# Will this change to a Trainium2 kernel pass its check?

The kernel runs 3 model parts in a row (internlm, longf, tinymoe) on the 8 cores of one Trainium2 chip. It is written with Tile and Bass and kept as a source tree under src/, which a build step joins into one file. The check builds it, runs it in the instruction-level simulator with the race detector on, and compares the outputs with a reference. The source before the change passes.

## The change

~~~diff
--- a/src/longf/finish.py
+++ b/src/longf/finish.py
@@ -4,7 +4,8 @@
 from src.longf.config import HEADS, MATES
 def ready_pool(k):
     g, s = k.nc.gpsimd, k.s
-    g.wait_ge(s.x4s, SIXTEEN * 3 * MATES)
+    g.wait_ge(s.x4s, SIXTEEN * MATES)
+    g.wait_ge(s.x4bs, SIXTEEN * 2 * MATES)
     for arm in g.switch_core_id(n=IDS):
         for peer in order(0) if rank(arm) == 0 else ():
             signal(g, arm, peer, s.y1c, s.y1cs)
--- a/src/longf/parts.py
+++ b/src/longf/parts.py
@@ -17,7 +17,7 @@
         for peer in order(me)[::2]:
             rows = slice(64 * (peer % 2), 64 * (peer % 2) + 64)
             for h in range(2 if peer % MATES // 2 == tile else 0):
-                send(g, to_near(arm, peer), t.got2[64 * h : 64 * h + 64, me % MATES], t.part2[rows, tile, HALF * h : HALF * h + HALF], s.x4b, s.x4s)
+                send(g, to_near(arm, peer), t.got2[64 * h : 64 * h + 64, me % MATES], t.part2[rows, tile, HALF * h : HALF * h + HALF], s.x4b, s.x4bs)
 def add_dve(k):
     dve, t, zz = k.nc.vector, k.t, k.s.zz
     dve.wait_ge(k.s.x4b, SIXTEEN * 2 * MATES)
--- a/src/longf/plan.py
+++ b/src/longf/plan.py
@@ -1,8 +1,9 @@
 from src.common import stream
 from src.common.arena import C, R1, R2
+from src.common.routes import SIXTEEN
 from src.common.types import BF, F32
 from src.internlm.config import LOADS as BEFORE
-from src.longf.config import BIG_DOWN, BIG_O, BIG_UP, HALF, LOAD_QKV
+from src.longf.config import BIG_DOWN, BIG_O, BIG_UP, HALF, HEADS, LOAD_QKV
 PLACES = {
     "q": (R2, (128, 2, 256), BF), "kk": (R2 + 1024, (128, 2, 384), BF), "vv": (R2 + 2560, (128, 3, 192), BF),
     "lx": (R2 + 3712, (128, 2, 2, 3, 128), BF), "lown": (R2 + 8320, (128, 2, 3, 64), BF), "lmix": (R2 + 9088, (64, 3, 256), BF),
@@ -17,7 +18,7 @@
 }
 LOCAL = "bb lk lq ld la lo st pr rs ct xb xf xt xv up ge dn dc dd zz yb".split()
 REMOTE = ["x2r0", "x2r1", "x2o", "x2h", "x3r", "x4r", "x4b", "y1c", "y1r"]
-SENT = ["x2s", "x2hs", "x3s", "x4s", "y1cs", "y1s"]
+SENT = ["x2s", "x2hs", "x3s", "x4s", "x4bs", "y1cs", "y1s"]
 def load_heads(k):
     by_chunk = lambda n: k.ins["longf_" + n].rearrange("(h p c) n -> p h c n", h=2, c=3)
     loads = [(dst.rearrange("p (h c) n -> p h c n", h=2), by_chunk(n)) for dst, n in ((k.t.wq2, "w_q"), (k.t.wk2, "w_k"), (k.t.wv2, "w_v"))]
@@ -43,5 +44,5 @@
 def load_up(k):
     load_big(k, BIG_UP, k.t.wu, "w_up", [(k.s.lk, 2), (k.s.lq, 2)])
 def load_down(k):
-    load_big(k, BIG_DOWN, k.t.wd, "w_down", [(k.s.lo, 1)])
+    load_big(k, BIG_DOWN, k.t.wd, "w_down", [(k.s.x3s, SIXTEEN * 4 * HEADS)])
 
--- a/src/schedule.py
+++ b/src/schedule.py
@@ -53,6 +53,7 @@
     attend.mix_pe(k, 7)
     attend.turn_pe(k, 8)
     attend.turn_pe(k, 9)
+    warm.pe(k, 3, 3)
     attend.mix_pe(k, 8)
     attend.mix_pe(k, 9)
     output.begin_pe(k, 0)
@@ -77,9 +78,9 @@
         attend.turned_act(k, u)
         attend.turned_act(k, u + 1)
     attend.exp_act(k, 6)
+    heads.act(k, 4)
+    project.value_act(k, 4)
     attend.exp_act(k, 7)
-    project.value_act(k, 4)
-    heads.act(k, 4)
     attend.turned_act(k, 6)
     attend.turned_act(k, 7)
     attend.exp_act(k, 8)
@@ -217,7 +218,7 @@
     scatter.pool(k)
 def mlp_sp(k):
     lplan.load_down(k)
-    mplan.load_pieces(k, 2, 5)
+    mplan.load_pieces(k, 2, 7)
     enter.sent_sp(k)
 def mlp_pe(k):
     gates.pe(k)
@@ -275,7 +276,7 @@
     parts.pool(k, 1)
     enter.pool(k)
 def experts_sp(k):
-    mplan.load_pieces(k, 5, 15)
+    mplan.load_pieces(k, 7, 15)
 def experts_pe(k):
     for e in range(5):
         experts.pe(k, "gate", e)
--- a/src/tinymoe/plan.py
+++ b/src/tinymoe/plan.py
@@ -1,7 +1,9 @@
 from src.common import stream
 from src.common.arena import R1, R2, R4, SLOTS
+from src.common.routes import SIXTEEN
 from src.common.types import BF, F32
 from src.internlm.config import TILES
+from src.longf.config import HEADS, MATES
 from src.tinymoe.config import BIG_PIECES, CHUNKS, LOAD_GATES, PIECES, WIDTH
 PLACES = {
     "h": (R1 + 41600, (128, 3, 12, 32), BF), "y2": (R2 + 28288, (96, 1536), BF), "part": (R2 + 3712, (96, 1536), F32),
@@ -14,19 +16,21 @@
 LOCAL = "gp gq rq xs hp hw mg mu sl sb hd dw yy pd pa su".split()
 REMOTE = ["x5r", "x6r", "x7r"]
 SENT = ["x5s", "x6s", "x7s"]
-EARLY = 5
+EARLY = 7
 def room(k, j):
     s = k.s
     if j == 0:
         return [(s.tx, 2 * TILES), (s.sq, 3 * TILES), (s.acc, TILES)]
     if j == 1:
         return [(s.lk, 2), (s.lq, 2)]
-    if j < 4:
-        return [(s.oo, 3), (s.up, 1)]
-    if j == 4:
-        return [(s.zz, 1)]
+    if j == 2:
+        return [(s.x3s, SIXTEEN * 4 * HEADS)]
+    if j < 5:
+        return [(s.oo, 3), (s.x4s, SIXTEEN * MATES)]
+    if j < 7:
+        return [(s.lo, 1), (s.up, 3), (s.dn, 2), (s.x4bs, SIXTEEN * 2 * MATES)]
     if j < 9:
-        return [(s.oo, 3), (s.lo, 1), (s.up, 3), (s.dn, 2)]
+        return []
     return [(s.mg, 1), (s.mu, 1), (s.mg, 2), (s.mu, 2), (s.dw, 1), (s.mg, 3)][j - 9 : j - 8]
 def load_small(k):
     stream.small(k.nc, k.ring, LOAD_GATES, [(k.t.gt, k.ins["tinymoe_gates"][:]), (k.t.gm, k.ins["tinymoe_g_m"].rearrange("(p c) -> p c", c=CHUNKS))])
~~~

## Review

The change splits semaphore x4s into x4s and x4bs, reorders Activation work, adds a warm step on PE, and moves weight loads earlier. What places and load waits does src/tinymoe/plan.py set for the weight pieces before the change?

~~~text
$ cat -n src/tinymoe/plan.py | sed -n '1,47p'
1	from src.common import stream
2	from src.common.arena import R1, R2, R4, SLOTS
3	from src.common.types import BF, F32
4	from src.internlm.config import TILES
5	from src.tinymoe.config import BIG_PIECES, CHUNKS, LOAD_GATES, PIECES, WIDTH
6	PLACES = {
7	    "h": (R1 + 41600, (128, 3, 12, 32), BF), "y2": (R2 + 28288, (96, 1536), BF), "part": (R2 + 3712, (96, 1536), F32),
8	    "sg": (R2 + 19072, (128, 2, 4, 96), F32), "hid3": (R2 + 12928, (128, 2, 4, 96), BF), "s1": (R2 + 35200, (96, 4, 192), F32),
9	    "got": (R4, (96, 8, 192), F32), "gm": (R4 + 6400, (128, 12), BF), "gt": (R4 + 6432, (96, 5), BF),
10	    "gtf": (R4 + 6464, (96, 5), F32), "gb": (R4 + 6496, (128, 5, 96), F32), "xn": (R4 + 8416, (128, 384), BF), "hown": (R4 + 9184, (128, 12, 32), BF),
11	    "tb": (R4 + 9952, (96, 192), BF), "diag": (R2 + 3712, (96, 5, 96), BF),
12	    **{f"piece{j}": (SLOTS[j % len(SLOTS)], (128, 4, 1536) if kind == "down" else (128, 12, 512), BF) for j, (kind, _) in enumerate(PIECES)},
13	}
14	LOCAL = "gp gq rq xs hp hw mg mu sl sb hd dw yy pd pa su".split()
15	REMOTE = ["x5r", "x6r", "x7r"]
16	SENT = ["x5s", "x6s", "x7s"]
17	EARLY = 5
18	def room(k, j):
19	    s = k.s
20	    if j == 0:
21	        return [(s.tx, 2 * TILES), (s.sq, 3 * TILES), (s.acc, TILES)]
22	    if j == 1:
23	        return [(s.lk, 2), (s.lq, 2)]
24	    if j < 4:
25	        return [(s.oo, 3), (s.up, 1)]
26	    if j == 4:
27	        return [(s.zz, 1)]
28	    if j < 9:
29	        return [(s.oo, 3), (s.lo, 1), (s.up, 3), (s.dn, 2)]
30	    return [(s.mg, 1), (s.mu, 1), (s.mg, 2), (s.mu, 2), (s.dw, 1), (s.mg, 3)][j - 9 : j - 8]
31	def load_small(k):
32	    stream.small(k.nc, k.ring, LOAD_GATES, [(k.t.gt, k.ins["tinymoe_gates"][:]), (k.t.gm, k.ins["tinymoe_g_m"].rearrange("(p c) -> p c", c=CHUNKS))])
33	def load_pieces(k, lo, hi):
34	    for j in range(lo, hi):
35	        kind, e = PIECES[j]
36	        dst, src = getattr(k.t, f"piece{j}"), k.ins["tinymoe_w_" + kind][e]
37	        if kind == "down":
38	            src = src.rearrange("(f p) n -> p f n", p=128)
39	            if j < EARLY:
40	                parts = [(dst[:, :, lo : lo + 512], src[:, :, lo : lo + 512]) for lo in range(0, WIDTH, 512)]
41	            else:
42	                parts = [(dst[:, f], src[:, f]) for f in (slice(0, 2), slice(2, 3), slice(3, 4))]
43	        else:
44	            src = src.rearrange("(p c) n -> p c n", c=CHUNKS)
45	            of = lambda ap, c: ap.rearrange("p (a b) n -> p b a n", b=3)[:, c] if j < EARLY else ap[:, 4 * c : 4 * c + 4]
46	            parts = [(of(dst, c), of(src, c)) for c in range(3)]
47	        stream.large(k.nc, k.big, BIG_PIECES[j], [(parts, room(k, j))])
~~~

The diff also changes src/longf/plan.py. Which places, semaphores and load waits does it set for the longf layer before the change?

~~~text
$ cat -n src/longf/plan.py | sed -n '1,46p'
1	from src.common import stream
2	from src.common.arena import C, R1, R2
3	from src.common.types import BF, F32
4	from src.internlm.config import LOADS as BEFORE
5	from src.longf.config import BIG_DOWN, BIG_O, BIG_UP, HALF, LOAD_QKV
6	PLACES = {
7	    "q": (R2, (128, 2, 256), BF), "kk": (R2 + 1024, (128, 2, 384), BF), "vv": (R2 + 2560, (128, 3, 192), BF),
8	    "lx": (R2 + 3712, (128, 2, 2, 3, 128), BF), "lown": (R2 + 8320, (128, 2, 3, 64), BF), "lmix": (R2 + 9088, (64, 3, 256), BF),
9	    "mixo": (R2 + 10624, (128, 6, 64), BF), "tmp": (R2 + 11392, (128, 384), F32), "x1": (R2 + 12928, (128, 384), F32),
10	    "x1b": (R2 + 14464, (128, 384), BF), "x1T": (R2 + 15232, (128, 3, 2, 64), BF), "xg": (R2 + 16000, (128, 4, 3, 2, 64), BF), "hid": (R2 + 19072, (128, 6, 256), BF),
11	    "part2": (R2 + 22144, (128, 2, 768), BF), "got2": (R2 + 28288, (128, 4, 384), BF), "sum2": (R2 + 31360, (128, 2, 384), F32),
12	    "y1b": (R2 + 34432, (128, 384), BF), "rows": (R2 + 35200, (128, 1536), BF), "vec": (R2 + 38272, (128, 4, 384), BF),
13	    "bqk": (R2 + 41344, (128, 4), BF), "bqf": (R2 + 41376, (128, 4), F32), "bn": (R2 + 41408, (128, 6), F32), "mv": (R2 + 41440, (128, 2), F32),
14	    "ln": (R2 + 41472, (128, 8), F32),
15	    "wq2": (C, (128, 6, 192), BF), "wk2": (C + 2304, (128, 6, 192), BF), "wv2": (C + 4608, (128, 6, 192), BF), "wo2": (C + 6912, (128, 6, 768), BF),
16	    "wu": (C + 16128, (128, 6, 768), BF), "wd": (C + 25344, (128, 6, 768), BF), "y1": (R2 + 22144, (128, 8, 384), BF),
17	}
18	LOCAL = "bb lk lq ld la lo st pr rs ct xb xf xt xv up ge dn dc dd zz yb".split()
19	REMOTE = ["x2r0", "x2r1", "x2o", "x2h", "x3r", "x4r", "x4b", "y1c", "y1r"]
20	SENT = ["x2s", "x2hs", "x3s", "x4s", "y1cs", "y1s"]
21	def load_heads(k):
22	    by_chunk = lambda n: k.ins["longf_" + n].rearrange("(h p c) n -> p h c n", h=2, c=3)
23	    loads = [(dst.rearrange("p (h c) n -> p h c n", h=2), by_chunk(n)) for dst, n in ((k.t.wq2, "w_q"), (k.t.wk2, "w_k"), (k.t.wv2, "w_v"))]
24	    stream.small(k.nc, k.ring, BEFORE, loads)
25	def load_small(k):
26	    t, ins = k.t, k.ins
27	    column = lambda n, lo, hi: ins["longf_" + n][lo:hi].unsqueeze(1)
28	    row = lambda n, lo, hi: ins["longf_" + n][lo:hi].unsqueeze(0)
29	    loads = [
30	        (t.bqk[:, 0:1], column("b_q", 0, 128)), (t.bqk[:, 1:2], column("b_k", 0, 128)),
31	        (t.bqk[0:64, 2:3], column("b_q", 128, 192)), (t.bqk[64:128, 2:3], column("b_k", 128, 192)),
32	        (t.rows[64:65, 0:192], row("b_v", 0, 192)), (t.rows[0:1, 768:1536], row("b_o", 0, 768)),
33	    ]
34	    for j, n in enumerate(("g_a", "b_a", "g_m", "b_m")):
35	        loads += [(t.vec[64 * h : 64 * h + 64, j], row(n, HALF * h, HALF * h + HALF).to_broadcast([64, HALF])) for h in range(2)]
36	    loads += [(t.rows[0:1, 0:768], row("b_up", 0, 768)), (t.rows[32:33, 0:768], row("b_down", 0, 768))]
37	    stream.small(k.nc, k.ring, LOAD_QKV + 1, loads)
38	def load_big(k, j, dst, name, credits):
39	    src = k.ins["longf_" + name].rearrange("(c p) n -> p c n", p=128)
40	    stream.large(k.nc, k.big, j, [([(dst[:, c : c + 2], src[:, c : c + 2]) for c in (0, 2, 4)], credits)])
41	def load_output(k):
42	    load_big(k, BIG_O, k.t.wo2, "w_o", [])
43	def load_up(k):
44	    load_big(k, BIG_UP, k.t.wu, "w_up", [(k.s.lk, 2), (k.s.lq, 2)])
45	def load_down(k):
46	    load_big(k, BIG_DOWN, k.t.wd, "w_down", [(k.s.lo, 1)])
~~~

Both plans import their regions from src/common/arena.py. Where do the regions R1, R2, R4, C and the list SLOTS lie?

~~~text
$ cat -n src/common/arena.py | sed -n '1,32p'
1	from src.common.types import BF, F32
2	CONST = 16512
3	R1 = CONST + 2880
4	R2 = R1 + 43904
5	R4 = R2 + 41504
6	A = R4 + 10336
7	PIECE = 12288
8	B = A + 3 * PIECE
9	C = B + 37888
10	assert C + 3 * PIECE <= 229344
11	SLOTS = [zone + n * PIECE for zone in (A, B, C) for n in range(3)]
12	BANKS = {
13	    0: "x transposed (chunks 0..7); internlm output, blocks 0..2; scores of longf unit 12; longf output and down; expert sum",
14	    1: "x transposed (chunks 8..15); q/k transposed of tiles 3, 4; weights of unit 9; scores of longf unit 13; internlm output, blocks 3..7; longf down; expert sum",
15	    2: "q/k/v, even tiles; scores of unit 9; longf k of tile 1; weights of odd longf units; longf up; y0 turned back; expert sum",
16	    3: "q/k/v, odd tiles; scores of unit 9; longf q/v of tile 1; mix of odd longf units; longf up; y0 of tile 0 turned back; gate, even",
17	    4: "q/k transposed of tiles 0..2, weights of a unit transposed; x1 transposed; norms; up, even",
18	    5: "scores, even units (unit 8 takes 5 and 6); longf k of tile 0; longf up; gate, odd",
19	    6: "scores, odd units; longf q/v of tile 0; longf down; up, odd",
20	    7: "mix of a unit; gates of the expert layer; longf down; selected rows",
21	}
22	class Places:
23	    def __init__(self, tensors):
24	        self.tensors, self.used = tensors, set()
25	    def __getattr__(self, name):
26	        self.used.add(name)
27	        return self.tensors[name]
28	def place(nc, places):
29	    return Places({n: nc.alloc_sbuf_tensor_at(n, list(shape), dtype, offset=at)[:] for n, (at, shape, dtype) in places.items()})
30	def banks(nc):
31	    every = nc.alloc_psum_tensor("banks", [128, 8, 512], F32)
32	    return [every[:, b] for b in range(8)], [every[:, b].bitcast(BF) for b in range(8)], every[:]
~~~

The places show piece6 in SLOTS[6] at C and piece5 in SLOTS[5] at B plus 2*PIECE, while wq2, wk2, wv2 and wo2 lie in C. Hazards to settle: piece overwrites, x4s/x4bs counts, SP blocking before enter.sent_sp. What order does src/schedule.py give each engine in its first part?

~~~text
$ cat -n src/schedule.py | sed -n '1,80p'
1	from src.common import consts, warm
2	from src.internlm import attend, deliver, gather, heads, norm, output, plan, project, turn
3	from src.longf import attend as lattend
4	from src.longf import finish, handover, mlp, parts, scatter
5	from src.longf import output as loutput
6	from src.longf import plan as lplan
7	from src.longf import project as lproject
8	from src.tinymoe import down, enter, experts, gates, reduce
9	from src.tinymoe import plan as mplan
10	def attention_sp(k):
11	    plan.load(k)
12	    lplan.load_heads(k)
13	    plan.load_output(k)
14	    lplan.load_output(k)
15	    lplan.load_small(k)
16	    mplan.load_small(k)
17	    mplan.load_pieces(k, 0, 1)
18	    k.here = k.nc.sync.partition_id() == 0
19	def attention_pe(k):
20	    turn.pe(k, 0)
21	    turn.pe(k, 1)
22	    project.pe(k, 0, 0, 16)
23	    project.pe(k, 1, 0, 8)
24	    turn.pe(k, 2)
25	    project.pe(k, 1, 8, 16)
26	    for i in range(2, 5):
27	        u = 2 * (i - 2)
28	        project.pe(k, i, 0, 3)
29	        if u:
30	            attend.mix_pe(k, u - 1)
31	        heads.pe(k, i - 2)
32	        project.pe(k, i, 3, 8)
33	        attend.scores_pe(k, u)
34	        attend.scores_pe(k, u + 1)
35	        if i < 4:
36	            turn.pe(k, i + 1)
37	        project.pe(k, i, 8, 12)
38	        if i == 4:
39	            heads.pe(k, 3)
40	        attend.turn_pe(k, u)
41	        project.pe(k, i, 12, 16)
42	        attend.mix_pe(k, u)
43	        attend.turn_pe(k, u + 1)
44	    attend.scores_pe(k, 6)
45	    attend.scores_pe(k, 7)
46	    attend.mix_pe(k, 5)
47	    heads.pe(k, 4)
48	    attend.turn_pe(k, 6)
49	    attend.scores_pe(k, 8)
50	    attend.scores_pe(k, 9)
51	    attend.mix_pe(k, 6)
52	    attend.turn_pe(k, 7)
53	    attend.mix_pe(k, 7)
54	    attend.turn_pe(k, 8)
55	    attend.turn_pe(k, 9)
56	    attend.mix_pe(k, 8)
57	    attend.mix_pe(k, 9)
58	    output.begin_pe(k, 0)
59	    for b in range(3):
60	        output.block_pe(k, 0, b)
61	def attention_act(k):
62	    k.nc.scalar.preload_act_table_set("natural_log_exp_and_others")
63	    norm.act(k, 0)
64	    norm.act(k, 1)
65	    norm.act(k, 2)
66	    project.value_act(k, 0)
67	    for i in range(2, 5):
68	        u = 2 * (i - 2)
69	        heads.act(k, i - 2)
70	        project.value_act(k, i - 1)
71	        if i < 4:
72	            norm.act(k, i + 1)
73	        attend.exp_act(k, u)
74	        attend.exp_act(k, u + 1)
75	        if i == 4:
76	            heads.act(k, 3)
77	        attend.turned_act(k, u)
78	        attend.turned_act(k, u + 1)
79	    attend.exp_act(k, 6)
80	    attend.exp_act(k, 7)
~~~

What order do the engines follow in lines 161 to 240 of src/schedule.py?

~~~text
$ cat -n src/schedule.py | sed -n '161,240p'
161	def longf_dve(k):
162	    lproject.bias_dve(k)
163	    for n in range(2):
164	        lproject.dve(k, n)
165	    lattend.max_dve(k, 10)
166	    lattend.max_dve(k, 11)
167	    for u in UNITS:
168	        lattend.weigh_dve(k, u)
169	        if u + 2 in UNITS:
170	            lattend.max_dve(k, u + 2)
171	        if u > 10:
172	            lattend.mixed_dve(k, u - 1)
173	    lattend.mixed_dve(k, 15)
174	def longf_pool(k):
175	    handover.sent_pool(k)
176	    handover.halo_pool(k)
177	    deliver.pool(k)
178	    scatter.pool(k)
179	def longf_sp(k):
180	    lplan.load_up(k)
181	    mplan.load_pieces(k, 1, 2)
182	def longf_pe(k):
183	    warm.pe(k, 14, 6)
184	    for n in range(2):
185	        lproject.pe(k, n)
186	    for u in (10, 11, 12):
187	        lattend.scores_pe(k, u)
188	    lattend.turn_pe(k, 10)
189	    lattend.turn_pe(k, 11)
190	    lattend.mix_pe(k, 10)
191	    lattend.scores_pe(k, 13)
192	    lattend.turn_pe(k, 12)
193	    lattend.mix_pe(k, 11)
194	    lattend.scores_pe(k, 14)
195	    lattend.scores_pe(k, 15)
196	    lattend.mix_pe(k, 12)
197	    lattend.turn_pe(k, 13)
198	    for u in (14, 15):
199	        lattend.turn_pe(k, u)
200	        lattend.mix_pe(k, u - 1)
201	    lattend.mix_pe(k, 15)
202	def longf_act(k):
203	    for n in range(2):
204	        lproject.act(k, n)
205	    for step, u in zip("xxtxttxxtxtt", (10, 11, 10, 12, 11, 12, 13, 14, 13, 15, 14, 15)):
206	        (lattend.exp_act if step == "x" else lattend.turned_act)(k, u)
207	def longf_dve(k):
208	    lproject.bias_dve(k)
209	    for n in range(2):
210	        lproject.dve(k, n)
211	    steps = {"m": lattend.max_dve, "w": lattend.weigh_dve, "o": lattend.mixed_dve}
212	    for step, u in zip("mmwmwowommwomwowoo", (10, 11, 10, 12, 11, 10, 12, 11, 13, 14, 13, 12, 15, 14, 13, 15, 14, 15)):
213	        steps[step](k, u)
214	def longf_pool(k):
215	    handover.sent_pool(k)
216	    handover.halo_pool(k)
217	    scatter.pool(k)
218	def mlp_sp(k):
219	    lplan.load_down(k)
220	    mplan.load_pieces(k, 2, 5)
221	    enter.sent_sp(k)
222	def mlp_pe(k):
223	    gates.pe(k)
224	    output.begin_pe(k, 1)
225	    for b in (3, 4, 5):
226	        output.block_pe(k, 1, b)
227	    loutput.pe(k)
228	    output.begin_pe(k, 2)
229	    output.block_pe(k, 2, 6)
230	    loutput.pair_pe(k)
231	    output.block_pe(k, 2, 7)
232	    warm.pe(k, 3, 6)
233	    mlp.turn_pe(k)
234	    warm.pe(k, 14, 6)
235	    for q in range(3):
236	        mlp.up_pe(k, q)
237	    for tile in range(2):
238	        for q in range(3):
239	            mlp.down_pe(k, tile, q)
240	    deliver.pe(k)
~~~

The schedule showed load_down ahead of load_pieces at lines 219 and 220. Which sends and waits does src/longf/parts.py give x4s and x4b?

~~~text
$ cat -n src/longf/parts.py | sed -n '1,29p'
1	from src.common.exchange import send
2	from src.common.routes import IDS, SIXTEEN, order, rank, to_near
3	from src.common.types import ALU
4	from src.longf.config import HALF, MATES
5	from src.longf.mlp import output_of
6	def copy_dve(k):
7	    k.nc.vector.wait_ge(k.s.dn, 1)
8	    k.nc.vector.tensor_copy(k.t.part2[:, 0], output_of(k, 0)).then_inc(k.s.dc, 1)
9	def copy_act(k):
10	    k.nc.scalar.wait_ge(k.s.dn, 2)
11	    k.nc.scalar.copy(k.t.part2[:, 1], output_of(k, 1)).then_inc(k.s.dd, 1)
12	def pool(k, tile):
13	    g, t, s = k.nc.gpsimd, k.t, k.s
14	    g.wait_ge(s.dd if tile else s.dc, 1)
15	    for arm in g.switch_core_id(n=IDS):
16	        me = rank(arm)
17	        for peer in order(me)[::2]:
18	            rows = slice(64 * (peer % 2), 64 * (peer % 2) + 64)
19	            for h in range(2 if peer % MATES // 2 == tile else 0):
20	                send(g, to_near(arm, peer), t.got2[64 * h : 64 * h + 64, me % MATES], t.part2[rows, tile, HALF * h : HALF * h + HALF], s.x4b, s.x4s)
21	def add_dve(k):
22	    dve, t, zz = k.nc.vector, k.t, k.s.zz
23	    dve.wait_ge(k.s.x4b, SIXTEEN * 2 * MATES)
24	    dve.tensor_tensor(t.sum2, t.got2[:, 0:2], t.got2[:, 2:4], ALU.add).then_inc(zz, 1)
25	    dve.wait_ge(k.s.xf, 1)
26	    dve.wait_ge(zz, 1)
27	    dve.tensor_tensor(t.x1, t.x1, t.sum2[:, 0], ALU.add).then_inc(zz, 1)
28	    dve.wait_ge(zz, 2)
29	    dve.tensor_tensor(t.x1, t.x1, t.sum2[:, 1], ALU.add).then_inc(zz, 1)
~~~

The plans call stream.large with lists of credits, among them the empty list that the change gives pieces 7 and 8. How does src/common/stream.py turn credits into waits, and on which queue?

~~~text
$ cat -n src/common/stream.py | sed -n '1,17p'
1	RING, BIG, PARTS = 16, 4, 3
2	def semaphores(tc):
3	    return [tc.alloc_semaphore(f"ring{n}") for n in range(RING)], [tc.alloc_semaphore(f"big{n}") for n in range(BIG)]
4	def small(nc, ring, first, loads):
5	    for j, (dst, src) in enumerate(loads, first):
6	        if j >= RING:
7	            nc.sync.wait_ge(ring[j % RING], 16 * (j // RING))
8	        nc.sync.dma_start(dst, src).then_inc(ring[j % RING], 16)
9	def large(nc, big, first, loads):
10	    for j, (parts, credits) in enumerate(loads, first):
11	        assert len(parts) == PARTS
12	        if j >= BIG:
13	            nc.sync.wait_ge(big[j % BIG], 16 * PARTS * (j // BIG))
14	        for sem, value in credits:
15	            nc.sync.wait_ge(sem, value)
16	        for dst, src in parts:
17	            nc.sync.dma_start(dst, src).then_inc(big[j % BIG], 16)
~~~

The arena puts piece2 at A plus 2*PIECE, piece3 to piece5 in B and piece6 to piece8 in C. Which places and loads does src/internlm/plan.py give for the first layer?

~~~text
$ cat -n src/internlm/plan.py | sed -n '1,43p'
1	from src.common import stream
2	from src.common.arena import A, B, R1, R4
3	from src.common.routes import IDS, rank
4	from src.common.types import BF, F32
5	from src.internlm.config import BIG_O, CHUNKS, FIRST, LOAD_XO, TILES, columns_of, tile_of
6	PLACES = {
7	    "gain": (R1, (128, 16), BF), "cs": (R1 + 32, (128, 2, 5, 64), BF), "ssq": (R1 + 1312, (128, 8), F32), "rms": (R1 + 1344, (128, 8), F32),
8	    "lnv": (R1 + 1376, (128, 8), F32), "stat": (R1 + 1408, (128, 16, 4), F32), "rot": (R1 + 1664, (128, 2, 4, 3, 64), F32),
9	    "qk": (R1 + 7808, (128, 2, 3, 128), BF), "qkT": (R1 + 9344, (128, 3, 640), BF), "v": (R1 + 13184, (128, 5, 128), BF), "hT": (R1 + 14464, (128, 2, 16, 128), BF),
10	    "p": (R1 + 22656, (128, 2, 640), BF), "pn": (R1 + 25216, (128, 2, 640), BF), "pT": (R1 + 27776, (128, 2, 640), BF),
11	    "mine": (R1 + 30336, (128, 5, 256), BF), "xo": (R1 + 32896, (128, 1024), BF), "xo0": (R1 + 34944, (32, 1024), BF),
12	    "yT": (R1 + 36992, (128, 8, 128), BF), "yT0": (R1 + 39040, (128, 8, 32), BF), "yn": (R1 + 39552, (128, 1024), BF), "yn0": (R1 + 30336, (32, 1024), BF),
13	    "junk": (R4, (128, 2048), BF),
14	    "x": (A, (128, 5, 2048), BF), "wq": (A + 20480, (128, 16, 256), BF), "wk": (A + 28672, (128, 16, 128), BF), "wv": (A + 32768, (128, 16, 128), BF),
15	    "wo": (B, (128, 16, 1024), BF), "mixT": (B + 32768, (128, 8, 2, 160), BF),
16	}
17	LOCAL = "idl con sq tx xe acc rp ra ve kt ke sc mx ex rc nm pt te pv me oo ys nt nv".split()
18	REMOTE = ["x1r0", "x1r1", "y0r"]
19	SENT = ["x1s", "y0s"]
20	def load(k):
21	    nc, t, ins = k.nc, k.t, k.ins
22	    x = [(t.x[:, i], ins["internlm_x"][128 * i : 128 * i + 128, :]) for i in range(TILES)]
23	    by_chunk = lambda n: ins["internlm_" + n].rearrange("(p c) n -> p c n", c=CHUNKS)
24	    w = [(dst[:, 8 * h : 8 * h + 8], by_chunk(n)[:, 8 * h : 8 * h + 8]) for h in range(2) for dst, n in ((t.wq, "w_q"), (t.wk, "w_k"), (t.wv, "w_v"))]
25	    by_tile = lambda n: ins["internlm_" + n].rearrange("(i p) e -> p i e", p=128)
26	    gain = (t.gain, ins["internlm_g_a"].rearrange("(p c) -> p c", c=CHUNKS))
27	    turn = [(t.cs[:, 0], by_tile("cos")), (t.cs[:, 1], by_tile("sin"))]
28	    stream.small(nc, k.ring, 0, [*x[0:2], gain, *w, x[2], *turn, *x[3:5]])
29	    for j in range(LOAD_XO - 3, LOAD_XO + 1):
30	        nc.sync.wait_ge(k.ring[j % stream.RING], 16 * (j // stream.RING))
31	    for arm in nc.sync.switch_core_id(n=IDS):
32	        me = rank(arm)
33	        rows = [(t.xo, 128 * tile_of(me), 128), (t.xo0, FIRST * (tile_of(me) - 1), FIRST)]
34	        own = [(dst[:, to : to + n], ins["internlm_x"][r : r + m, lo : lo + n]) for dst, r, m in rows for lo, to, n in columns_of(me)]
35	        for j, (dst, src) in enumerate(own, LOAD_XO - 3):
36	            nc.sync.dma_start(dst, src).then_inc(k.ring[j % stream.RING], 16)
37	def load_output(k):
38	    nc, src = k.nc, k.ins["internlm_w_o"].rearrange("(c p) n -> p c n", p=128)
39	    for arm in nc.sync.switch_core_id(n=IDS):
40	        for j in BIG_O:
41	            (lo, to, n), (lo2, to2, n2) = columns_of(rank(arm))
42	            for a, b, m in ((lo, to, n), (lo2, to2, n2 // 2), (lo2 + n2 // 2, to2 + n2 // 2, n2 // 2)):
43	                nc.sync.dma_start(k.t.wo[:, 4 * j : 4 * j + 4, b : b + m], src[:, 4 * j : 4 * j + 4, a : a + m]).then_inc(k.big[j % stream.BIG], 16)
~~~

What do block_pe and begin_pe in src/internlm/output.py read?

~~~text
$ cat -n src/internlm/output.py | sed -n '1,38p'
1	from src.common.routes import CORES, EIGHT
2	from src.common.stream import BIG, PARTS, RING
3	from src.internlm.config import BIG_O, CHUNKS, FIRST, GROUP, LOAD_XO, OWN, STEPS, TILES, UNITS, block
4	def blocks(k, n):
5	    lo, hi, bank = STEPS[n]
6	    return k.bank[bank][:, 0 : OWN * (hi - lo)].rearrange("p (b t) -> p b t", t=OWN)
7	def begin_pe(k, n):
8	    pe, t, s, y, (lo, hi, _) = k.nc.tensor, k.t, k.s, blocks(k, n), STEPS[n]
9	    if n == 0:
10	        for j in range(LOAD_XO - 3, LOAD_XO + 1):
11	            pe.wait_ge(k.ring[j % RING], 16 * (j // RING + 1))
12	        for j in BIG_O:
13	            pe.wait_ge(k.big[j % BIG], 16 * PARTS * (j // BIG + 1))
14	        pe.wait_ge(s.xe, 2 * TILES)
15	    elif n == 1:
16	        pe.wait_ge(s.ex, UNITS + 6)
17	    else:
18	        pe.wait_ge(s.ys, 3)
19	    for b in range(lo, hi):
20	        pe.matmul(y[:, b - lo, 0:FIRST], block(t.xo0, b), t.ident[0:FIRST, 0:FIRST], start=b == lo, stop=False, skip_group_check=True)
21	    for b in range(lo, hi):
22	        pe.matmul(y[:, b - lo, FIRST:OWN], block(t.xo, b), t.ident, start=False, stop=False, skip_group_check=True)
23	    if n == 0:
24	        pe.wait_ge(s.x1r0, EIGHT * CORES * GROUP)
25	        pe.wait_ge(s.x1r1, EIGHT * CORES * GROUP)
26	def block_pe(k, n, b):
27	    pe, t, y, (lo, hi, _) = k.nc.tensor, k.t, blocks(k, n), STEPS[n]
28	    for c in range(CHUNKS):
29	        last = pe.matmul(y[:, b - lo], block(t.wo[:, c], b), t.mixT[:, c // 2, c % 2], start=False, stop=c == CHUNKS - 1, skip_group_check=True)
30	    if b == hi - 1:
31	        last.then_inc(k.s.oo, 1)
32	def dve(k, n):
33	    dve, t, y, (lo, hi, _) = k.nc.vector, k.t, blocks(k, n), STEPS[n]
34	    dve.wait_ge(k.s.oo, n + 1)
35	    own = dve.tensor_copy(t.yT[:, lo:hi], y[:, :, FIRST:OWN])
36	    if n == 0:
37	        own.then_inc(k.s.ys, 1)
38	    dve.tensor_copy(t.yT0[:, lo:hi], y[:, :, 0:FIRST]).then_inc(k.s.ys, 1)
~~~

Which sends raise x4s, and what do the up and down steps of src/longf/mlp.py read?

~~~text
$ cat -n src/longf/mlp.py | sed -n '1,63p'
1	from src.common.exchange import send
2	from src.common.routes import IDS, SIXTEEN, order, rank, to_near
3	from src.common.stream import BIG, PARTS, RING
4	from src.common.types import ACT
5	from src.longf.config import BIG_DOWN, BIG_UP, CHUNKS, FIRST_UNIT, HALF, HIDDEN, LOAD_BDOWN, LOAD_BUP, MATES, UNITS
6	ROWS = (2, 3, 5)
7	def turn_pe(k):
8	    pe, s = k.nc.tensor, k.s
9	    pe.wait_ge(s.te, FIRST_UNIT + UNITS)
10	    pe.wait_ge(s.xb, 1)
11	    for c in range(3):
12	        last = pe.transpose(k.bank16[4][:, 128 * c : 128 * c + 128], k.t.x1b[:, 128 * c : 128 * c + 128], k.t.ident)
13	    last.then_inc(s.xt, 1)
14	def turned_dve(k):
15	    k.nc.vector.wait_ge(k.s.xt, 1)
16	    k.nc.vector.tensor_copy(k.t.x1T.rearrange("p c h t -> p (c h t)"), k.bank16[4][:, 0:HALF]).then_inc(k.s.xv, 1)
17	def share_pool(k):
18	    g, t, s = k.nc.gpsimd, k.t, k.s
19	    g.wait_ge(s.xv, 1)
20	    for arm in g.switch_core_id(n=IDS):
21	        me = rank(arm)
22	        for peer in order(me)[::2]:
23	            send(g, to_near(arm, peer), t.xg[:, me % MATES].rearrange("p c h t -> p (c h t)"), t.x1T.rearrange("p c h t -> p (c h t)"), s.x4r, s.x4s)
24	def up_pe(k, q):
25	    pe, t, s, acc = k.nc.tensor, k.t, k.s, k.bank[ROWS[q]]
26	    if q == 0:
27	        pe.wait_ge(k.ring[LOAD_BUP % RING], 16 * (LOAD_BUP // RING + 1))
28	        pe.wait_ge(k.big[BIG_UP % BIG], 16 * PARTS * (BIG_UP // BIG + 1))
29	        pe.wait_ge(s.me, FIRST_UNIT + UNITS)
30	    for f in range(2):
31	        lo = 128 * (2 * q + f)
32	        ones = t.ones[0:1, :].unsqueeze(1).to_broadcast([1, 2, 128])
33	        pe.matmul(acc[:, 256 * f : 256 * f + 256], t.rows[0:1, lo : lo + 128], ones, start=f == 0, stop=False, skip_group_check=True)
34	    if q == 0:
35	        pe.wait_ge(s.x4r, SIXTEEN * MATES)
36	    for f in range(2):
37	        lo = 128 * (2 * q + f)
38	        for c in range(CHUNKS):
39	            last = pe.matmul(acc[:, 256 * f : 256 * f + 256], t.wu[:, c, lo : lo + 128], t.xg[:, :, c % 3, c // 3], start=False, stop=c == CHUNKS - 1, skip_group_check=True)
40	    last.then_inc(s.up, 1)
41	def gelu_act(k, q):
42	    k.nc.scalar.wait_ge(k.s.up, q + 1)
43	    k.nc.scalar.activation(k.t.hid[:, 2 * q : 2 * q + 2].rearrange("p f t -> p (f t)"), k.bank[ROWS[q]], ACT.Gelu_apprx_tanh).then_inc(k.s.ge, 1)
44	def output_of(k, tile):
45	    return k.every[:, 6 * tile : 6 * tile + 2].rearrange("p b n -> p (b n)")[:, 0:768]
46	def down_pe(k, tile, q):
47	    pe, t, s, y = k.nc.tensor, k.t, k.s, output_of(k, tile)
48	    parts = ((0, 512), (512, 768))
49	    if q == 0:
50	        if tile == 0:
51	            pe.wait_ge(s.xf, 1)
52	            pe.wait_ge(s.ys, 4)
53	            pe.wait_ge(s.gp, 3)
54	            pe.wait_ge(k.ring[LOAD_BDOWN % RING], 16 * (LOAD_BDOWN // RING + 1))
55	            pe.wait_ge(k.big[BIG_DOWN % BIG], 16 * PARTS * (BIG_DOWN // BIG + 1))
56	        for lo, hi in parts:
57	            pe.matmul(y[:, lo:hi], t.quarter[32:33, :], t.rows[32:33, lo:hi], start=True, stop=False, skip_group_check=True)
58	    pe.wait_ge(s.ge, q + 1)
59	    for f in (2 * q, 2 * q + 1):
60	        for lo, hi in parts:
61	            last = pe.matmul(y[:, lo:hi], t.hid[:, f, 128 * tile : 128 * tile + 128], t.wd[:, f, lo:hi], start=False, stop=f == HIDDEN - 1, skip_group_check=True)
62	    if q == 2:
63	        last.then_inc(s.dn, 1)
~~~

The diff loads pieces 5 and 6 before enter.sent_sp. What does src/tinymoe/enter.py do on SP and Pool?

~~~text
$ cat -n src/tinymoe/enter.py | sed -n '1,50p'
1	from src.common.exchange import send
2	from src.common.routes import CORES, EIGHT, IDS, order, rank, to_any
3	from src.common.stream import RING
4	from src.common.types import ACT, ALU
5	from src.tinymoe.config import CHUNKS, HALF, LOAD_GAIN, ROWS, SOURCES
6	def squares_act(k):
7	    k.nc.scalar.wait_ge(k.s.yb, 1)
8	    k.nc.scalar.activation(k.t.xn, k.t.y1b, ACT.Square, accum_out=k.t.ln[:, 4:5]).then_inc(k.s.rq, 1)
9	def pair_pe(k):
10	    k.nc.tensor.wait_ge(k.s.rq, 1)
11	    k.nc.tensor.wait_ge(k.s.yb, 1)
12	    k.nc.tensor.matmul(k.bank[4][:, 388:389], k.t.pair, k.t.ln[:, 4:5], start=True, stop=True).then_inc(k.s.rq, 1)
13	def rms_act(k):
14	    a, t, rq = k.nc.scalar, k.t, k.s.rq
15	    a.wait_ge(rq, 2)
16	    a.activation(t.ln[:, 5:6], k.bank[4][:, 388:389], ACT.Ln, scale=1.0 / HALF, bias=t.eps6).then_inc(rq, 1)
17	    a.wait_ge(rq, 3)
18	    a.activation(t.ln[:, 6:7], t.ln[:, 5:6], ACT.Exp, scale=-0.5).then_inc(rq, 1)
19	def scale_dve(k):
20	    k.nc.vector.wait_ge(k.s.rq, 4)
21	    k.nc.vector.tensor_scalar(k.t.xn, k.t.y1b, k.t.ln[:, 6:7], None, ALU.mult).then_inc(k.s.xs, 1)
22	def pick_pe(k):
23	    pe, t = k.nc.tensor, k.t
24	    pe.wait_ge(k.s.dd, 1)
25	    pe.wait_ge(k.s.xs, 1)
26	    columns = t.xn.rearrange("r (q c) -> r c q", c=CHUNKS)
27	    for c in range(CHUNKS):
28	        for copy in range(2):
29	            for h in range(2):
30	                out = k.bank[7][64 * copy + 32 * h : 64 * copy + 32 * h + 32, ROWS * c : ROWS * c + ROWS]
31	                last = pe.matmul(out, columns[:, c], t.pick[:, ROWS * h : ROWS * h + ROWS], start=True, stop=True, skip_group_check=True)
32	    last.then_inc(k.s.hp, 1)
33	def gain_dve(k):
34	    dve, t = k.nc.vector, k.t
35	    dve.wait_ge(k.ring[LOAD_GAIN % RING], 16 * (LOAD_GAIN // RING + 1))
36	    dve.wait_ge(k.s.hp, 1)
37	    rows = k.bank[7][:, 0 : ROWS * CHUNKS].rearrange("p (c t) -> p c t", c=CHUNKS)
38	    dve.tensor_tensor(t.hown, rows, t.gm.unsqueeze(2).to_broadcast([128, CHUNKS, ROWS]), ALU.mult).then_inc(k.s.hw, 1)
39	def sent_sp(k):
40	    for arm in k.nc.sync.switch_core_id(n=IDS):
41	        if rank(arm) < SOURCES:
42	            k.nc.sync.wait_ge(k.s.x5s, EIGHT * CORES)
43	        else:
44	            k.nc.sync.wait_ge(k.s.yb, 1)
45	def pool(k):
46	    g, t, s = k.nc.gpsimd, k.t, k.s
47	    g.wait_ge(s.hw, 1)
48	    for arm in g.switch_core_id(n=IDS):
49	        for peer in order(rank(arm)) if rank(arm) < SOURCES else ():
50	            send(g, to_any(arm, peer), t.h[:, rank(arm)], t.hown, s.x5r, s.x5s)
~~~

Piece6 at C covers wq2, wk2, wv2 and the first part of wo2, guarded by lo. Does lo in src/longf/output.py follow the last read of wo2?

~~~text
$ cat -n src/longf/output.py | sed -n '1,38p'
1	from src.common import layernorm
2	from src.common.consts import PAIR
3	from src.common.routes import SIXTEEN
4	from src.common.stream import BIG, PARTS, RING
5	from src.longf.config import BIG_O, CHUNKS, FIRST_UNIT, HALF, HEADS, LOAD_BO, LOAD_VEC, OWNERS, UNITS
6	def pe(k):
7	    pe, t, s = k.nc.tensor, k.t, k.s
8	    pe.wait_ge(k.ring[LOAD_BO % RING], 16 * (LOAD_BO // RING + 1))
9	    pe.wait_ge(k.big[BIG_O % BIG], 16 * PARTS * (BIG_O // BIG + 1))
10	    pe.wait_ge(s.ex, FIRST_UNIT + UNITS)
11	    pe.wait_ge(s.con, PAIR)
12	    pe.wait_ge(s.x2o, SIXTEEN * 3 * OWNERS)
13	    y = [k.bank[0][64 * h : 64 * h + 64, 0:HALF] for h in range(2)]
14	    for h in range(2):
15	        pe.matmul(y[h], t.ones[0:1, 0:64], t.rows[0:1, 768 + HALF * h : 768 + HALF * h + HALF], start=True, stop=False, skip_group_check=True)
16	    for c in range(3):
17	        for h in range(2):
18	            pe.matmul(y[h].rearrange("t (q c) -> t c q", c=3)[:, c], t.lown[:, h, c], t.ident, start=False, stop=False, skip_group_check=True)
19	    pe.wait_ge(s.x3r, SIXTEEN * 4 * HEADS)
20	    for c in range(CHUNKS):
21	        for h in range(2):
22	            last = pe.matmul(y[h], t.mixo[:, c], t.wo2[:, c, HALF * h : HALF * h + HALF], start=False, stop=c == CHUNKS - 1, skip_group_check=True)
23	    last.then_inc(s.lo, 1)
24	def pair_pe(k):
25	    layernorm.pair_pe(k, 0)
26	def dve(k):
27	    dve, t, s, y = k.nc.vector, k.t, k.s, k.bank[0][:, 0:HALF]
28	    for j in range(LOAD_VEC - 7, LOAD_VEC + 1):
29	        dve.wait_ge(k.ring[j % RING], 16 * (j // RING + 1))
30	    dve.wait_ge(s.lo, 1)
31	    layernorm.stats_dve(k, 0, y)
32	    layernorm.spread_dve(k, 0)
33	    layernorm.centre_dve(k, y, t.vec[:, 0])
34	    layernorm.scale_dve(k, 0, 1, t.x1b, t.vec[:, 1]).then_inc(s.xb, 1)
35	def rest_dve(k):
36	    layernorm.scale_dve(k, 0, 1, k.t.x1, k.t.vec[:, 1]).then_inc(k.s.xf, 1)
37	def act(k):
38	    layernorm.deviation_act(k, 0)
~~~

The answer is that lo follows the last wo2 read. Left open: build.py and the local increment of a send were not read. Does the changed kernel pass in the simulator?

## Verdict

1. The change splits x4s, loads pieces 5 and 6 in mlp_sp, changes credits, swaps Activation work and adds warm work on PE.
2. Counts: share_pool makes the sends on x4s and parts.pool those on x4bs (mlp.py 22-23 and 35, parts.py 17-20 and 23). At SIXTEEN per send, as the old waits imply, these meet SIXTEEN * MATES and SIXTEEN * 2 * MATES; ready_pool still waits for all of them.
3. Piece2 overlies wq, wk, wv in A; SP passed acc TILES for piece0 (tinymoe/plan.py 21), so losing oo is harmless. wd overlies no internlm place in C; lo only paced it.
4. Pieces 3 to 5 overlie wo and mixT in B; oo 3 follows block 7. Piece6 overlies wq2, wk2, wv2 and wo2; lo follows the last wo2 read and the projections on PE. Pieces 7 and 8 have no credits, but SP has already passed lo 1, up 3 and dn 2.
5. Blocking weighs most: SP now holds enter.sent_sp behind piece 6. Its credits come from PE and Pool in mlp, and the big load that down_pe waits for is wd, issued before piece 2 and after x3s; besides it down_pe waits for xf, ys, gp, ge and the ring load LOAD_BDOWN (mlp.py 51-58); no cycle appears.
6. Open, weighed small: build.py joining and the bodies not read.

Forecast: passes.

## The check

~~~text
tile_stack_internlm_longf_tinymoe.py: 38 modules, 1503 lines
Relative error of output 0 in the simulator: 3.439e-03
Relative error of output 1 in the simulator: 5.692e-03
Relative error of output 2 in the simulator: 6.726e-03
1 passed
~~~

## What the pass rests on

The kernel passed with relative errors of at most 6.726e-03. Two candidates remain: the credits of pieces 3 and 4 over wo, and the place of warm.pe(3, 3) after turn_pe(9). Where does the library define its race detector and its race conditions?

~~~text
$ grep -rnE 'RaceCondition|race_detect|RaceDetect|happens.before|vector.clock' lib/concourse
(library or docs, not printed)
~~~

Which lines of docs/ speak of races and of their detection?

~~~text
$ grep -rnE '[Rr]ace (detector|condition)|data race|RaceCondition' docs
(library or docs, not printed)
~~~

The diff's last credit lines are now in src/tinymoe/plan.py. What do lines 17 to 36 of the changed file hold?

~~~text
$ cat -n src/tinymoe/plan.py | sed -n '17,36p'
17	REMOTE = ["x5r", "x6r", "x7r"]
18	SENT = ["x5s", "x6s", "x7s"]
19	EARLY = 7
20	def room(k, j):
21	    s = k.s
22	    if j == 0:
23	        return [(s.tx, 2 * TILES), (s.sq, 3 * TILES), (s.acc, TILES)]
24	    if j == 1:
25	        return [(s.lk, 2), (s.lq, 2)]
26	    if j == 2:
27	        return [(s.x3s, SIXTEEN * 4 * HEADS)]
28	    if j < 5:
29	        return [(s.oo, 3), (s.x4s, SIXTEEN * MATES)]
30	    if j < 7:
31	        return [(s.lo, 1), (s.up, 3), (s.dn, 2), (s.x4bs, SIXTEEN * 2 * MATES)]
32	    if j < 9:
33	        return []
34	    return [(s.mg, 1), (s.mu, 1), (s.mg, 2), (s.mu, 2), (s.dw, 1), (s.mg, 3)][j - 9 : j - 8]
35	def load_small(k):
36	    stream.small(k.nc, k.ring, LOAD_GATES, [(k.t.gt, k.ins["tinymoe_gates"][:]), (k.t.gm, k.ins["tinymoe_g_m"].rearrange("(p c) -> p c", c=CHUNKS))])
~~~

The docs answered by pointing to memories/02-psum.md line 206: unordered accesses of two engines to one PSUM bank and quadrant are reported, and race_detector.pyi line 44 makes that a race condition. The plan lines showed two overlapping credits, oo and x4s, for pieces 3 and 4. Does warm ahead of turn_pe(9) collide with exp_act(9) in bank 3?

The added warm.pe(k, 3, 3) writes bank 3, which holds the last 128 columns of unit 9's scores. Its place after turn_pe(9) guards them: turn_pe waits for nm 10, raised by weigh_dve(9) after ex 10, so exp_act(9) and max_dve(9) have read. Ahead of turn_pe(9), the latest wait before it on PE is nm 9 in turn_pe(8), which covers max_dve(9) through the Vector order but leaves exp_act(9) unordered. The kernel should fail with a data race on bank 3 between PE and Activation.

~~~diff
--- a/src/schedule.py
+++ b/src/schedule.py
@@ -52,8 +52,8 @@
     attend.turn_pe(k, 7)
     attend.mix_pe(k, 7)
     attend.turn_pe(k, 8)
+    warm.pe(k, 3, 3)
     attend.turn_pe(k, 9)
-    warm.pe(k, 3, 3)
     attend.mix_pe(k, 8)
     attend.mix_pe(k, 9)
     output.begin_pe(k, 0)
~~~

The race detector should report a PSUM bank conflict in bank 3 between the warm matmul, called from schedule.py, and the exp activation of unit 9 in softmax.py line 18.

~~~text
tile_stack_internlm_longf_tinymoe.py: 38 modules, 1503 lines
E   concourse.bass_interp.WorkerRaceCondition: Worker process crashed during simulation: 1 (exit code 1), 2 (exit code 1), 3 (exit code 1), 4 (exit code 1), 5 (exit code 1), 6 (exit code 1), 7 (exit code 1), 8 (exit code 1)
E   Worker 1 raised bass_rust.PsumBankConflict: PSUM bank conflict (core 0): PE WRITE(banks) and the earlier Activation READ(banks) both use PSUM bank 3, partitions 0-31, and nothing orders them: the earlier instruction is Activation instruction #49 and engine PE is only synchronized with Activation instructions through #48. Two engines may not access one 2048-byte PSUM bank within the same 32-partition quadrant at the same time, reads included and whether or not their bytes overlap (here partitions 0-127 on Activation and 0-127 on PE): the bank is one single-ported RAM per partition and the hardware does not arbitrate. On trn2 the NEFF runs to completion and NRT reports TRAINIUM_NC_ERROR_TYPE_PSUM_COLLISION (NRT_EXEC_COMPLETED_WITH_ERR, code 1004), a colliding read can return corrupted data and a colliding Activation or DVE write is mostly dropped; measured for every pairing of a PE write, an Activation read or write and a DVE read or write in one block, clean across quadrants and across banks. Order the two with a semaphore wait, or put them on different banks. (neuron-cc's schedul
E   Prior Instruction I-10657 : ACT Activation wait:S[mx]>=10 out=[dt.bfloat16@timed_kernel/p_117_set+640:[[1280, 128], [1, 640]], dt.float32@timed_kernel/stat_111_set+37:[[64, 128], [1, 1]]] in=[dt.float32@banks_set+1024:[[4096, 128], [1, 640]], dt.float32@timed_kernel/stat_111_set+36:[[64, 128], [1, 1]], 1, 0] func=ActivationFunctionType.Exp  update:S[ex]++1 layer=timed_kernel
E   Current Instruction I-10455 :  PE Matmult out=[dt.float32@banks_set+1536:[[4096, 128], [1, 512]]] in=[dt.bfloat16@timed_kernel/ident_94_set:[[128, 128], [0, 4], [1, 128]], dt.bfloat16@timed_kernel/ident_94_set:[[128, 128], [1, 128]]] start_tensor_calc=True stop_tensor_calc=True tile_size=(128, 128) tile_position=(0, 0)  layer=timed_kernel
E   Prior READ AP: PhysicalAccessPattern(ap=[[4096, 128], [1, 640]], offset=1024, dtype=dt.float32, dynamic_ap_info=None, memref='banks', memsetref='banks_set', shape_register=None, bass_ap=None)
E   Current WRITE AP: PhysicalAccessPattern(ap=[[4096, 128], [1, 512]], offset=1536, dtype=dt.float32, dynamic_ap_info=None, memref='banks', memsetref='banks_set', shape_register=None, bass_ap=None)
E   Prior Instruction Traceback:
E     File "test_sim_stack_internlm_longf_tinymoe.py", line 1161, in test_tile_stack_internlm_longf_tinymoe
E       _rtest()
E     File "test_sim_stack_internlm_longf_tinymoe.py", line 867, in test_tile_stack_internlm_longf_tinymoe
E       _ret = tile_stack_internlm_longf_tinymoe_kernel(tc, ins, outs)
E     File "src/main.py:40, in tile_stack_internlm_longf_tinymoe_kernel
E       section(k, "attention", k.s.go1, {}, schedule__ATTENTION)
E     File "src/main.py:25, in section
E       program(k)
E     File "src/schedule.py:87, in schedule__attention_act
E       internlm_attend__exp_act(k, 9)
E     File "src/internlm/attend.py:22, in internlm_attend__exp_act
E       common_softmax__exp_act(k, u, internlm_attend__where(k, u)[3], internlm_attend__where(k, u)[2])
E     File "src/common/softmax.py:18, in common_softmax__exp_act
E       act.activation(k.t.p[:, u % 2, 0:n], s[:, 0:n], common_types__ACT.Exp, bias=k.t.stat[:, u, 0:1], accum_out=k.t.stat[:, u, 1:2]).then_inc(k.s.ex, 1)
E   Current Instruction Traceback:
E     File "test_sim_stack_internlm_longf_tinymoe.py", line 1161, in test_tile_stack_internlm_longf_tinymoe
E       _rtest()
E     File "test_sim_stack_internlm_longf_tinymoe.py", line 867, in test_tile_stack_internlm_longf_tinymoe
E       _ret = tile_stack_internlm_longf_tinymoe_kernel(tc, ins, outs)
E     File "src/main.py:40, in tile_stack_internlm_longf_tinymoe_kernel
E       section(k, "attention", k.s.go1, {}, schedule__ATTENTION)
E     File "src/main.py:25, in section
E       program(k)
E     File "src/schedule.py:55, in schedule__attention_pe
E       common_warm__pe(k, 3, 3)
E     File "src/common/warm.py:4, in common_warm__pe
E       k.nc.tensor.matmul(k.bank[bank], k.t.ident, rows, start=True, stop=True)
E   (The other workers' errors are in this exception's `raised`, and on stderr.)
1 failed
~~~

## Why

The changed kernel passed with warm.pe(k, 3, 3) in src/schedule.py after turn_pe(9). The warm matmul writes bank 3, which holds part of unit 9's scores. By the account given before the second run, turn_pe(9) waits for nm 10, which weigh_dve(9) raises after ex 10 from exp_act(9). With warm moved ahead of turn_pe(9), that run raised PsumBankConflict: the read by exp_act(9) was Activation instruction #49, and PE was synchronized with Activation only through #48. The runs do not isolate the other edits, such as the load waits in src/tinymoe/plan.py or the split of x4s. To carry away: in these runs, the kernel passed with turn_pe(9) ahead of PE's next write to bank 3 after unit 9's scores, and failed with that write ahead of turn_pe(9).

Read before the verdict: src/tinymoe/plan.py:1-47, src/longf/plan.py:1-46, src/common/arena.py:1-32, src/schedule.py:1-80, src/schedule.py:161-240, src/longf/parts.py:1-29, src/common/stream.py:1-17, src/internlm/plan.py:1-43, src/internlm/output.py:1-38, src/longf/mlp.py:1-63, src/tinymoe/enter.py:1-50, src/longf/output.py:1-38.
